# Will this change to a Trainium2 kernel pass its check?

The kernel runs 3 model parts in a row (unet, mamba780, pythia1b) on the 8 cores of one Trainium2 chip. It is written with Tile and Bass and kept as a source tree under src/, which a build step joins into one file. The check builds it, runs it in the instruction-level simulator with the race detector on, and compares the outputs with a reference. The source before the change passes.

## The change

~~~diff
--- a/src/schedule.py
+++ b/src/schedule.py
@@ -25,11 +25,13 @@
     conv.block1(k)
     load.late_dmas(k)
     after_gather(k, 0, k.act)
+    stream.issue_by(k.act, k.sem("w.c2"), unet.taps(k, 2, TAPS[2:])[0])
     prep.dmas(k)
     warm(k, 27, k.ps[7])
     conv.convolve1(k)
-    after_gather(k, 0, k.sp)
-    stream.issue(k, unet.L_C2, unet.taps(k, 2, TAPS) + q[:1])
+    after_gather(k, 0, k.sp, k.pool)
+    stream.issue_by(k.pool, k.sem("w.qkv"), pythia.attention(k, "v"))
+    stream.issue(k, unet.L_C2, unet.taps(k, 2, TAPS[:2]) + q[:1])
     conv.block2(k)
     after_sends(k, 1, k.sp, k.act)
     stream.issue(k, unet.L_K, key[:1] + q[1:] + key[1:])
@@ -42,7 +44,7 @@
     conv.block3(k)
     after_gather(k, 2, k.sp)
     first, later = mamba.loads(k)
-    stream.issue(k, mamba.L_U, first + pythia.early(k) + later)
+    stream.issue(k, mamba.L_U, first + pythia.early(k) + later + mamba.output_loads(k))
     after_gather(k, 2, k.pool)
     stream.issue_by(k.pool, k.sem("w.dt"), mamba.dt_loads(k))
     prep.columns(k, k.ps[7])
@@ -60,7 +62,7 @@
     p_prep.keys(k, range(3, 6), (k.ps[0], k.ps[1]), k.ps[7])
 def mamba_stream(k, y0):
     after_gather(k, 4, k.sp)
-    stream.issue(k, mamba.L_O, mamba.output_loads(k) + pythia.values(k) + pythia.up(k, 0) + pythia.up(k, 1))
+    stream.issue(k, pythia.L_VP, pythia.values(k) + pythia.up(k, 0) + pythia.up(k, 1))
     output.own_rows(k, y0)
 def mamba_layer(k, y0):
     b = k.ps
@@ -95,7 +97,7 @@
     k.pool.wait_ge(k.sem("mj.pe"), 6)
     rows.residual(k)
     output.send_rows(k, y0)
-    stream.issue_by(k.pool, k.sem("w.qkv"), pythia.attention(k, "kv"))
+    stream.issue_by(k.pool, k.sem("w.qkv"), pythia.attention(k, "k"))
     rows.repeat(k)
     k.pe.wait_ge(k.sem("mf.ac"), 16)
     ssd.link(k, b[7])
--- a/src/unet/conv.py
+++ b/src/unet/conv.py
@@ -5,6 +5,8 @@
 from src.unet.config import B1, B2, BA, CHUNKS, CUT, G1, G2, GA, POS, S1, S2, TAPS, ZERO
 from src.unet import load
 from src.unet.plan import L_C1, L_C2
+def ready(k, c, first):
+    return [loaded(k, first), loaded(k, first + 1), (k.sem(f"w.c{c}"), 48)]
 def convolve(k, c, w, ready, g, wide, fold, between=None):
     pe, cv = k.pe, k.sem("un.cv")
     def taps(chunks, a, b, begin, end):
@@ -54,8 +56,7 @@
     activate(k, 0, wide, fold, ACT.Silu)
     send(k, 0, "gA")
 def convolve1(k):
-    ready = [loaded(k, L_C1), loaded(k, L_C1 + 1), (k.sem("w.c1"), 48)]
-    convolve(k, 0, k.sb["wc1"], ready, k.sb["gA"], k.ps[4], k.ps[5], load.vectors)
+    convolve(k, 0, k.sb["wc1"], ready(k, 1, L_C1), k.sb["gA"], k.ps[4], k.ps[5], load.vectors)
 def block2(k):
     vec, v, cv = k.sb["vec"], k.dve, k.sem("un.cv")
     wide, fold = k.ps[4][:], k.ps[5][:, 0:128]
@@ -67,7 +68,7 @@
     activate(k, 1, wide, fold, ACT.Silu)
     send(k, 1, "gB")
 def convolve2(k):
-    convolve(k, 1, k.sb["wc2"], [loaded(k, L_C2 + n) for n in range(3)], k.sb["gB"], k.ps[2], k.ps[3])
+    convolve(k, 1, k.sb["wc2"], ready(k, 2, L_C2), k.sb["gB"], k.ps[2], k.ps[3])
 def block3(k):
     s, vec, v, cv, dv = k.sb, k.sb["vec"], k.dve, k.sem("un.cv"), k.sem("un.res")
     v.wait_ge(k.sem("un.h"), 2)
--- a/src/unet/plan.py
+++ b/src/unet/plan.py
@@ -54,8 +54,8 @@
     ("ptc", (P, 4, 512), BF, "MA", 12288),
     ("yT", (P, CHUNKS, 384), BF, "YT", 0),
 ]
-L_C1, L_C2, L_Q, L_K, L_QS, L_KS = 0, 2, 5, 6, 7, 8
-LOADS = 9
+L_C1, L_C2, L_Q, L_K, L_QS, L_KS = 0, 2, 4, 5, 6, 7
+LOADS = 8
 def _rows(dst, src):
     by = src.rearrange("(r q) n -> r q n", q=160)
     return [(dst[:, 0:8], src.rearrange("(r q) n -> q r n", q=160)[0:128])] + [(dst[:, 8 + h], by[:, 128 + h : 160 : 2]) for h in range(2)]
~~~

## Review

The diff moves one wc2 load from the stream queue to semaphore w.c2, issues part of the w.qkv loads earlier, moves mamba's output loads to an earlier stream call, and renumbers the L_ constants. This call asks where those semaphores, the L_ constants and issue_by appear across src/.

~~~text
$ grep -rnE 'w\.qkv|w\.c[12]|w\.dt|L_[A-Z0-9]+|LOADS|issue_by|def loaded|def issue' src
src/mamba/output.py:7:from src.mamba.plan import L_O
src/mamba/output.py:29:    pe.wait_ge(*loaded(k, L_O))
src/mamba/plan.py:5:from src.unet.plan import LOADS as UNET_LOADS
src/mamba/plan.py:33:FIRST = UNET_LOADS
src/mamba/plan.py:34:L_U, L_UX, L_BC, L_BCX, L_KP, L_Z, L_ZX, L_O = range(FIRST, FIRST + 8)
src/mamba/plan.py:35:LOADS = FIRST + 8
src/mamba/prep.py:6:from src.mamba.plan import L_BC, L_BCX, L_U, L_UX, L_Z, L_ZX, vectors
src/mamba/prep.py:69:    for eng, loads in ((k.dve, (L_U, L_UX, L_BC, L_BCX)), (k.act, (L_Z, L_ZX))):
src/mamba/prep.py:79:    v.wait_ge(k.sem("w.dt"), 16 * 6)
src/pythia/output.py:6:from src.pythia.plan import L_DN0, L_DN1, L_PO
src/pythia/output.py:16:    pe.wait_ge(ring(k, L_PO), TURN * (L_PO // RING + 1))
src/pythia/output.py:21:    for load in (L_DN0, L_DN1):
src/pythia/plan.py:3:from src.mamba.plan import L_KP, LOADS as MAMBA_LOADS
src/pythia/plan.py:20:L_VP, L_UP0, L_UP1, L_PO, L_DN0, L_DN1 = range(MAMBA_LOADS, MAMBA_LOADS + 6)
src/pythia/attention.py:4:from src.pythia.plan import L_VP
src/pythia/attention.py:50:    pe.wait_ge(ring(k, L_VP), TURN * (L_VP // RING + 1))
src/pythia/ffn.py:4:from src.pythia.plan import L_UP0, L_UP1
src/pythia/ffn.py:8:    for load in (L_UP0, L_UP1):
src/pythia/qkv.py:8:    pe.wait_ge(k.sem("w.qkv"), 16 * 3)
src/pythia/prep.py:5:from src.pythia.plan import L_KP
src/pythia/prep.py:32:    pe.wait_ge(ring(k, L_KP), TURN * (L_KP // RING + 1))
src/schedule.py:19:    stream.issue(k, unet.L_C1, unet.taps(k, 1, TAPS[:2]))
src/schedule.py:32:    stream.issue(k, unet.L_C2, unet.taps(k, 2, TAPS) + q[:1])
src/schedule.py:35:    stream.issue(k, unet.L_K, key[:1] + q[1:] + key[1:])
src/schedule.py:36:    stream.issue_by(k.act, k.sem("w.v"), unet.value(k))
src/schedule.py:37:    stream.issue_by(k.act, k.sem("w.o"), unet.out(k))
src/schedule.py:41:    stream.issue_by(k.pool, k.sem("w.qkv"), pythia.attention(k, "q"))
src/schedule.py:45:    stream.issue(k, mamba.L_U, first + pythia.early(k) + later)
src/schedule.py:47:    stream.issue_by(k.pool, k.sem("w.dt"), mamba.dt_loads(k))
src/schedule.py:63:    stream.issue(k, mamba.L_O, mamba.output_loads(k) + pythia.values(k) + pythia.up(k, 0) + pythia.up(k, 1))
src/schedule.py:98:    stream.issue_by(k.pool, k.sem("w.qkv"), pythia.attention(k, "kv"))
src/schedule.py:151:    stream.issue(k, pythia.L_PO, pythia.out(k) + pythia.down(k, 0) + pythia.down(k, 1))
src/schedule.py:229:        k.sp.wait_ge(*stream.loaded(k, pythia.L_DN1))
src/common/stream.py:5:def loaded(k, i):
src/common/stream.py:7:def issue(k, first, loads):
src/common/stream.py:14:def issue_by(eng, sem, parts):
src/unet/plan.py:57:L_C1, L_C2, L_Q, L_K, L_QS, L_KS = 0, 2, 5, 6, 7, 8
src/unet/plan.py:58:LOADS = 9
src/unet/conv.py:7:from src.unet.plan import L_C1, L_C2
src/unet/conv.py:57:    ready = [loaded(k, L_C1), loaded(k, L_C1 + 1), (k.sem("w.c1"), 48)]
(48 lines in all)
~~~

The grep showed w.qkv waited at pythia/qkv.py:8 for 48 and ring waits computed from L_ numbers in plans. Following stream.issue and issue_by from the diff: how does common/stream.py map a load number to a semaphore and count?

~~~text
$ cat -n src/common/stream.py | sed -n '1,40p'
1	RING = 8
2	TURN = 48
3	def ring(k, i):
4	    return k.sem(f"w{i % RING}")
5	def loaded(k, i):
6	    return ring(k, i), TURN * (i // RING + 1)
7	def issue(k, first, loads):
8	    for i, parts in enumerate(loads, first):
9	        assert len(parts) == 3
10	        if i >= RING:
11	            k.sp.wait_ge(ring(k, i), TURN * (i // RING))
12	        for dst, src in parts:
13	            k.sp.dma_start(out=dst, in_=src).then_inc(ring(k, i), 16)
14	def issue_by(eng, sem, parts):
15	    for dst, src in parts:
16	        eng.dma_start(out=dst, in_=src).then_inc(sem, 16)
~~~

The issue calls at schedule.py:19 to 98 stand between other calls whose order decides the hazards. Following the hunks: what stands before and after each moved load, and what does after_gather wait for?

~~~text
$ cat -n src/schedule.py | sed -n '1,78p'
1	from concourse import mybir
2	from src.common import arena, stream
3	from src.common.exchange import GAIN, PIECES, arrival, on_rank0_wait, sends_done
4	from src.common.kernel import BF
5	from src.common.warm import warm
6	from src.common.tables import EXP, GELU, SILU, SQRT, load_table
7	from src.mamba import conv as m_conv, decay, gate, norm, output as m_output, plan as mamba, prep, proj, rows, ssd
8	from src.pythia import attention as p_attention, ffn, norm as p_norm, output as p_output, plan as pythia, prep as p_prep, qkv as p_qkv
9	from src.unet import attention, conv, load, output, plan as unet
10	from src.unet.config import TAPS
11	def after_sends(k, n, *engs):
12	    for eng in engs:
13	        eng.wait_ge(k.sem(f"agl{n}"), PIECES)
14	def after_gather(k, n, *engs):
15	    for eng in engs:
16	        eng.wait_ge(arrival(k, n, "B"), 16 * (n // 2 + 1))
17	def unet_layer(k):
18	    load.dmas(k)
19	    stream.issue(k, unet.L_C1, unet.taps(k, 1, TAPS[:2]))
20	    q, key = unet.query_key(k, "q"), unet.query_key(k, "k")
21	    load.turn(k)
22	    prep.columns_begin(k)
23	    rows.squares_begin(k)
24	    prep.masks(k)
25	    conv.block1(k)
26	    load.late_dmas(k)
27	    after_gather(k, 0, k.act)
28	    prep.dmas(k)
29	    warm(k, 27, k.ps[7])
30	    conv.convolve1(k)
31	    after_gather(k, 0, k.sp)
32	    stream.issue(k, unet.L_C2, unet.taps(k, 2, TAPS) + q[:1])
33	    conv.block2(k)
34	    after_sends(k, 1, k.sp, k.act)
35	    stream.issue(k, unet.L_K, key[:1] + q[1:] + key[1:])
36	    stream.issue_by(k.act, k.sem("w.v"), unet.value(k))
37	    stream.issue_by(k.act, k.sem("w.o"), unet.out(k))
38	    warm(k, 25, k.ps[0])
39	    conv.convolve2(k)
40	    after_sends(k, 1, k.pool)
41	    stream.issue_by(k.pool, k.sem("w.qkv"), pythia.attention(k, "q"))
42	    conv.block3(k)
43	    after_gather(k, 2, k.sp)
44	    first, later = mamba.loads(k)
45	    stream.issue(k, mamba.L_U, first + pythia.early(k) + later)
46	    after_gather(k, 2, k.pool)
47	    stream.issue_by(k.pool, k.sem("w.dt"), mamba.dt_loads(k))
48	    prep.columns(k, k.ps[7])
49	    prep.diagonals(k)
50	    warm(k, 24, k.ps[5])
51	    attention.run(k, p_prep.dmas)
52	    conv.send(k, 3, "gB")
53	    k.pe.wait_ge(k.sem("un.h"), 8)
54	    p_prep.keys(k, range(0, 3), (k.ps[4], k.ps[5]), k.ps[7])
55	    prep.gains(k)
56	    warm(k, 3, k.ps[7])
57	    output.project(k)
58	    prep.late_gains(k)
59	    p_prep.columns(k, k.ps[6])
60	    p_prep.keys(k, range(3, 6), (k.ps[0], k.ps[1]), k.ps[7])
61	def mamba_stream(k, y0):
62	    after_gather(k, 4, k.sp)
63	    stream.issue(k, mamba.L_O, mamba.output_loads(k) + pythia.values(k) + pythia.up(k, 0) + pythia.up(k, 1))
64	    output.own_rows(k, y0)
65	def mamba_layer(k, y0):
66	    b = k.ps
67	    k.pe.wait_ge(k.sem("pk.ac"), 6)
68	    norm.squares(k)
69	    output.turn_rows(k, b[5])
70	    def aside(k):
71	        proj.dt(k, b[0])
72	        norm.sums(k, b[7])
73	    proj.first(k, (b[3], b[1], b[2]), aside)
74	    decay.steps(k, b[0])
75	    norm.spread(k, b[6])
76	    decay.cumulate(k, b[0])
77	    decay.fades(k, 0, b[7], "mn.dv", 1)
78	    decay.fades(k, 1, b[0], "md.dv", 8)
~~~

stream.py:4-13 maps load i to w{i%8}, count 48 per turn, each load needing three parts; schedule.py:62-63 held the L_O loads behind after_gather 4. Hazards to work: overlap of wc2, v and L_O destinations; renumbered rings; Act and Pool queue blocking. From the plan hunk: where do wc2 and its neighbours lie, and what do taps return?

~~~text
$ cat -n src/unet/plan.py | sed -n '1,80p'
1	from concourse import bass
2	from src.common.kernel import BF, F32, P
3	from src.unet.config import CHUNKS, MINE, POS
4	PLAN = [
5	    ("eye", (P, 128), F32, "CONST", 0),
6	    ("groups", (P, 512), BF, "CONST", 512),
7	    ("groups_f", (P, 512), F32, "UA", 14944),
8	    ("eye_bf", (P, 128), BF, "CONST", 2560),
9	    ("ones_bf", (P, 128), BF, "CONST", 2816),
10	    ("wc1", (P, CHUNKS, 3, MINE), BF, "UW", 0),
11	    ("wc2", (P, CHUNKS, 3, MINE), BF, "UW", 9600),
12	    ("wq", (P, CHUNKS, 192), BF, "UW", 19200),
13	    ("wk", (P, CHUNKS, 192), BF, "UW", 23040),
14	    ("wv", (P, CHUNKS, MINE), BF, "UW", 26880),
15	    ("wo", (P, CHUNKS, MINE), BF, "UW", 30080),
16	    ("gA", (P, CHUNKS, POS), BF, "UG", 0),
17	    ("gB", (P, CHUNKS, POS), BF, "UG", 10240),
18	    ("xt", (P, 4, MINE), BF, "UA", 0),
19	    ("x0", (P, 512), BF, "UA", 1280),
20	    ("x1", (P, 128), BF, "UA", 2304),
21	    ("xn0", (P, 512), F32, "UA", 2560),
22	    ("xn1", (P, 128), F32, "UA", 4608),
23	    ("h0", (P, 512), BF, "UA", 5120),
24	    ("h1", (P, 128), BF, "UA", 6144),
25	    ("vrow", (16, MINE), BF, "UA", 6400),
26	    ("vrow4", (16, 128), BF, "UA", 6720),
27	    ("vec", (P, 11, 2), F32, "UA", 6976),
28	    ("gn_st", (P, 12), F32, "UA", 7072),
29	    ("gn_mv", (P, 4), F32, "UA", 7136),
30	    ("gn_gm", (P, 4), F32, "UA", 7168),
31	    ("gn_hi", (P, 4), BF, "CONST", 1536),
32	    ("gn_lo", (P, 4), BF, "CONST", 1568),
33	    ("gn_ms", (P, 2), F32, "CONST", 1600),
34	    ("gn_sc", (P, 2), F32, "UA", 7200),
35	    ("gn_bi", (P, 2), F32, "UA", 7232),
36	    ("brow", (4, 128), BF, "UA", 7264),
37	    ("brv", (1, MINE), BF, "UA", 7520),
38	    ("bcol", (P, 4), F32, "UA", 7840),
39	    ("bvb", (P, MINE), F32, "UA", 7872),
40	    ("q0", (P, 512), BF, "UA", 8512),
41	    ("k0", (P, 512), BF, "UA", 9536),
42	    ("qs", (P, 256), BF, "UA", 10560),
43	    ("ks", (P, 512), BF, "UA", 11072),
44	    ("v0", (P, 4, MINE), BF, "UA", 12096),
45	    ("negm", (P, 3, 4), BF, "UA", 13376),
46	    ("mrow", (P, 512), BF, "UA", 13408),
47	    ("mrowc", (P, 256), BF, "UA", 14432),
48	    ("rec0", (P, 512), F32, "UA", 14944),
49	    ("rec1", (P, 128), F32, "UA", 16992),
50	    ("inv64", (P, 128), BF, "CONST", 3072),
51	    ("warm", (P, 512), BF, "MA", 26496),
52	    ("neghalf", (P, 128), F32, "CONST", 3456),
53	    ("pt", (P, 2, 4, 512), BF, "UG", 0),
54	    ("ptc", (P, 4, 512), BF, "MA", 12288),
55	    ("yT", (P, CHUNKS, 384), BF, "YT", 0),
56	]
57	L_C1, L_C2, L_Q, L_K, L_QS, L_KS = 0, 2, 5, 6, 7, 8
58	LOADS = 9
59	def _rows(dst, src):
60	    by = src.rearrange("(r q) n -> r q n", q=160)
61	    return [(dst[:, 0:8], src.rearrange("(r q) n -> q r n", q=160)[0:128])] + [(dst[:, 8 + h], by[:, 128 + h : 160 : 2]) for h in range(2)]
62	def taps(k, c, js):
63	    return [_rows(k.sb[f"wc{c}"][:, :, j], k.ins[f"unet_w_c{c}"][j]) for j in js]
64	def query_key(k, x):
65	    dst, src, odd = k.sb[f"w{x}"], k.ins[f"unet_w_{x}"], k.rank(k.sp) % 2
66	    return [_rows(dst[:, :, 0:128], src[:, bass.ds(odd * 192, 128)]), _rows(dst[:, :, 128:192], src[:, 128:192])]
67	def value(k):
68	    dst, src, odd = k.sb["wv"], k.ins["unet_w_v"], k.rank(k.act) % 2
69	    return _rows(dst[:, :, 0:128], src[:, bass.ds(odd * 192, 128)]) + _rows(dst[:, :, 128:160], src[:, bass.ds(odd * 32 + 128, 32)])
70	def out(k):
71	    src, wo = k.ins["unet_w_o"], k.sb["wo"]
72	    by = src.rearrange("(k q) n -> q k n", q=320)
73	    last = src.rearrange("(k q) n -> k q n", q=320)[:, 128:192].rearrange("k (x h) n -> k x (h n)", h=2)
74	    return [(wo[:, 0:8:2], by[0:128]), (wo[:, 1:8:2], by[192:320]), (wo[:, 8:10].rearrange("p h n -> p (h n)"), last)]
~~~

In the same diff mamba.output_loads moves to the fourth stream batch, the one that starts at L_U. From mamba/plan.py:34 in the first grep: where are their destinations placed, how many loads are there, and in which order do first, later and output_loads come?

~~~text
$ cat -n src/mamba/plan.py | sed -n '1,80p'
1	from concourse import bass
2	from src.common.arena import pack
3	from src.common.kernel import BF, F32, P
4	from src.mamba.config import BC, CH, CHUNKS, EXTRA, HEADS, LAST, MINE, ROWS, U, WIDTH
5	from src.unet.plan import LOADS as UNET_LOADS
6	KC = CHUNKS + EXTRA
7	PLAN = pack("CONST", 4096, [("tri", (P, 128), F32), ("ones_f", (P, 128), F32), ("mask4", (P, 512), BF), ("mask_f", (P, 512), F32)])
8	PLAN += pack("MW", 0, [("wub", (P, KC, WIDTH), BF), ("wz", (P, KC, MINE), BF), ("wdt", (P, KC, HEADS), BF)])
9	PLAN += pack("CONST", 1632, [("tri_bf", (P, 128), BF), ("dah", (P, 18), BF), ("dal", (P, 18), BF), ("gT24", (P, 3, 32), BF)])
10	PLAN += pack("MO", 0, [("wor", (P, 3, CH), BF)])
11	PLAN += pack("UG", 0, [("rx", (ROWS, 3, CH), BF), ("r24", (96, 2, CH), BF), ("link", (P, 384), BF), ("put2", (P, 2, 128), BF), ("pb", (P, 2, CH), BF),
12	                       ("ssg24", (LAST, 8), F32), ("ssr", (96, 8, 3), F32)])
13	PLAN += pack("UG", 9216, [("yb", (P, 3, 512), BF)])
14	PLAN += pack("UG", 15360, [("p24", (96, 512), BF)])
15	PLAN += pack("MA", 7680, [("rb", (P, 3, CH), BF)])
16	PLAN += pack("UA", 6400, [
17	    ("E", (P, 18, 128), BF), ("vald", (P, 3, MINE), BF), ("vald2", (P, 2, MINE), BF), ("S1", (P, MINE), BF), ("S2", (P, MINE), BF),
18	    ("ysum", (P, 2, MINE), F32)])
19	PLAN += pack("UA", 19456, [("wcol", (P, 10), BF), ("pick", (P, 80), BF)])
20	PLAN += pack("UA", 2560, [("xrow", (LAST, CH), BF), ("xres", (P, 12, LAST), BF)])
21	PLAN += pack("MA", 0, [("sq", (P, CHUNKS, 384), BF)])
22	PLAN += pack("MA", 0, [("sz", (P, 3, MINE), BF), ("mg", (P, 3, MINE), BF), ("gT", (P, 3, 384), BF), ("sqj", (P, MINE), BF)])
23	PLAN += pack("MA", 7680, [("Rb", (P, 384), F32), ("uS", (P, 5, 392), BF), ("valT", (P, 3, 384), BF), ("putT", (P, 384), BF), ("getT", (P, 384), BF)])
24	PLAN += pack("MA", 16992, [
25	    ("dg", (P, 20, 128), BF), ("dskip", (P, 3, 128), BF), ("mvrow", (17, 128), BF), ("trow", (4, 640), BF), ("brow3", (1, 18), BF),
26	    ("gcol", (P, 17), F32), ("tapc", (P, 20), F32), ("b18", (P, 18), F32), ("skc", (P, 3), F32), ("rst", (P, 3), F32),
27	    ("dx", (P, 18), F32), ("dl", (P, 18), F32), ("dt", (P, 18), F32), ("da", (P, 18), F32), ("na", (P, 6), F32), ("nrl", (P, 18), F32),
28	    ("tot", (P, 18), F32), ("er", (P, 18), F32), ("de", (P, 18), F32), ("et", (P, 18), F32), ("ssq", (P, 3), F32),
29	    ("rs", (96, 3), F32), ("rs24", (24, 1), F32), ("pickx", (P, 80), F32),
30	    ("f2", (P, 12), F32), ("f3", (P, 6), F32)])
31	PLAN += pack("UG", 12288, [("pb2", (P, CH), BF)])
32	PLAN += pack("MA", 16992, [("rxs", (96, 3, 512), BF), ("vald3", (P, MINE), BF)])
33	FIRST = UNET_LOADS
34	L_U, L_UX, L_BC, L_BCX, L_KP, L_Z, L_ZX, L_O = range(FIRST, FIRST + 8)
35	LOADS = FIRST + 8
36	def _rows(dst, src):
37	    by = src.rearrange("(r q) n -> r q n", q=160)
38	    return [(dst[:, 0:8], src.rearrange("(r q) n -> q r n", q=160)[0:128])] + [(dst[:, 8 + h], by[:, 128 + h : 160 : 2]) for h in range(2)]
39	def _extra(dst, src):
40	    last = src[1408:1440].rearrange("(c h) n -> c h n", h=2)
41	    return [(dst[:, 10], src[1280:1408]), (dst[0:96, 11], src[1440:1536]), (dst[0:16, 12:14], last)]
42	def loads(k):
43	    wub, w = k.sb["wub"], {x: k.ins[f"mamba780_w_{x}"] for x in "zu"}
44	    mine = w["u"][:, bass.ds(k.rank(k.sp) * MINE, MINE)]
45	    out = []
46	    for dst, src in ((wub[:, :, U:BC], mine), (wub[:, :, BC:WIDTH], w["u"][:, 3072:3328]), (k.sb["wz"], w["z"])):
47	        out += [_rows(dst, src[0:1280]), _extra(dst, src)]
48	    return out[:4], out[4:]
49	def dt_loads(k):
50	    dst, src = k.sb["wdt"], k.ins["mamba780_w_dt"]
51	    return _rows(dst, src[0:1280]) + _extra(dst, src)
52	def output_loads(k):
53	    by = k.ins["mamba780_w_o"].rearrange("(m p) n -> p m n", p=128)
54	    return [[(k.sb["wor"][:, m], by[:, m]) for m in range(3)]]
55	def vectors(k):
56	    s, ins = k.sb, {x: k.ins[f"mamba780_{x}"] for x in ("g_a", "taps", "dt_bias", "a_log", "skip", "g_o")}
57	    g, r = ins["g_a"], s["mvrow"]
58	    by = g[0:1280].rearrange("(r q) -> r q", q=160)
59	    out = [(r[0:8, :], by[:, 0:128], False)]
60	    out += [(r[8 + h : 9 + h, :].rearrange("o (r c) -> o r c", r=8), by[:, 128 + h : 160 : 2].unsqueeze(0), True) for h in range(2)]
61	    out += [(r[10:11, :], g[1280:1408].unsqueeze(0), False), (r[11:12, 0:96], g[1440:1536].unsqueeze(0), False)]
62	    out += [(r[12 + h : 13 + h, 0:16], g[1408 + h : 1440 : 2].unsqueeze(0), True) for h in range(2)]
63	    out += [(r[14:17, :], ins["g_o"].rearrange("(m p) -> m p", p=128), False)]
64	    mine = ins["taps"][:, bass.ds(k.rank(k.act) * MINE, MINE)]
65	    out += [(s["trow"][:, 0:384], mine, False), (s["trow"][:, 384:640], ins["taps"][:, 3072:3328], False)]
66	    return out + [(s["brow3"][:, 6 * i : 6 * i + 6], ins[x].unsqueeze(0), False) for i, x in enumerate(("dt_bias", "a_log", "skip"))]
~~~

The diff calls pythia.attention with v and with k instead of kv, at an earlier place for v. From pythia/plan.py:20 in the first grep: what does attention return for each letter, and where does the v weight lie?

~~~text
$ cat -n src/pythia/plan.py | sed -n '1,80p'
1	from src.common.arena import pack
2	from src.common.kernel import BF, F32, P
3	from src.mamba.plan import L_KP, LOADS as MAMBA_LOADS
4	from src.pythia.config import CHUNKS, HEAD, NROWS, OWN, TOK, UP
5	PLAN = pack("PK", 0, [("kT", (P, 2, TOK, 128), BF), ("pwq", (P, CHUNKS, HEAD), BF), ("pwk", (P, CHUNKS, HEAD), BF), ("pwv", (P, CHUNKS, HEAD), BF),
6	                      ("vp", (P, TOK, HEAD), BF)])
7	PLAN += pack("MA", 0, [("kp", (P, TOK, HEAD), BF)])
8	PLAN += pack("UW", 0, [("wup", (P, CHUNKS, 128 * UP), BF)])
9	PLAN += [("wdown", (P, UP, 2048), BF, "MW", 0), ("pwo", (P, 2, 2048), BF, "MW", 32768)]
10	PLAN += pack("SPARE", 3584, [("prow", (NROWS, 128), BF), ("pcol", (P, NROWS), F32), ("rot", (64, 64), BF)])
11	PLAN += pack("UA", 1280, [("y2row", (TOK, 2048), BF)])
12	PLAN += pack("UA", 6400, [
13	    ("xT", (P, CHUNKS, TOK), BF), ("ha", (P, CHUNKS, TOK), BF), ("hm", (P, CHUNKS, TOK), BF), ("pgain", (P, 4, CHUNKS, TOK), BF), ("pt1", (P, CHUNKS, TOK), BF),
14	    ("xf", (P, OWN, TOK), F32), ("xsq", (P, OWN, TOK), BF), ("xh", (P, OWN, TOK), BF), ("rsb", (P, TOK), F32), ("lnm", (P, TOK), F32), ("lnr", (P, TOK), F32),
15	    ("dgs", (TOK, TOK), F32), ("qk", (P, 2, 2, TOK), BF), ("vT", (P, 2, TOK), F32), ("prod", (P, 2, TOK), F32), ("sS", (P, TOK), F32),
16	    ("pe1", (TOK, 130), BF), ("pT", (P, TOK), BF), ("dg2", (TOK, 2, TOK), F32), ("rp", (P, 2, TOK), F32), ("mixT", (P, 2, TOK), BF),
17	    ("upb", (P, UP, TOK), F32), ("hid", (P, UP, TOK), BF), ("eye8", (P, 128), BF)])
18	PLAN += pack("MA", 0, [("rv", (P, 8, 2 * TOK), F32), ("po", (P, CHUNKS, TOK), F32), ("ysl", (P, 2, TOK), F32),
19	                          ("y2s", (TOK, HEAD), BF), ("smx", (TOK, 4), F32)])
20	L_VP, L_UP0, L_UP1, L_PO, L_DN0, L_DN1 = range(MAMBA_LOADS, MAMBA_LOADS + 6)
21	def _thirds(dst, src, cuts):
22	    return [(dst[:, a:b], src[:, a:b]) for a, b in zip(cuts, cuts[1:])]
23	def _rows(x):
24	    return x.rearrange("(k p) n -> p k n", p=128)
25	def early(k):
26	    past = k.ins["pythia1b_k_past"].rearrange("b o s e -> s (b o) e")
27	    return [_thirds(k.sb["kp"], past, (0, 8, 16, 24))]
28	def attention(k, names):
29	    return [(k.sb[f"pw{x}"][:], _rows(k.ins[f"pythia1b_w_{x}"])) for x in names]
30	def values(k):
31	    return [_thirds(k.sb["vp"], k.ins["pythia1b_v_past"].rearrange("b o s e -> s (b o) e"), (0, 8, 16, 24))]
32	def up(k, half):
33	    cuts = (0, 3, 6, 8) if half == 0 else (8, 11, 14, 16)
34	    return [_thirds(k.sb["wup"], _rows(k.ins["pythia1b_w_up"]), cuts)]
35	def down(k, half):
36	    cuts = (0, 2, 3, 4) if half == 0 else (4, 6, 7, 8)
37	    return [_thirds(k.sb["wdown"], _rows(k.ins["pythia1b_w_down"]), cuts)]
38	def out(k):
39	    o, w = _rows(k.ins["pythia1b_w_o"]), k.sb["pwo"]
40	    return [[(w[:, 0], o[:, 0]), (w[:, 1, 0:1024], o[:, 1, 0:1024]), (w[:, 1, 1024:2048], o[:, 1, 1024:2048])]]
~~~

The plans showed wor in MO, pwv in PK, wc2 at UW 9600 and old L_O as load 16, new as 15. Following after_gather and the arenas MO and PK: where are these arenas based, and who are arrival's waiters and incrementers?

~~~text
$ grep -rnE 'arrival|"MO"|"PK"|"SPARE"|def pack|"CONST"|"UG":|"MW":|agl|\.clear|sem_clear|BASE|def on_rank0_wait|def sends_done' src
src/mamba/proj.py:1:from src.common.exchange import arrival
src/mamba/proj.py:13:        k.pe.wait_ge(arrival(k, GATHER, piece), value)
src/mamba/norm.py:1:from src.common.exchange import arrival
src/mamba/norm.py:10:            eng.wait_ge(arrival(k, GATHER, piece), value)
src/mamba/plan.py:7:PLAN = pack("CONST", 4096, [("tri", (P, 128), F32), ("ones_f", (P, 128), F32), ("mask4", (P, 512), BF), ("mask_f", (P, 512), F32)])
src/mamba/plan.py:9:PLAN += pack("CONST", 1632, [("tri_bf", (P, 128), BF), ("dah", (P, 18), BF), ("dal", (P, 18), BF), ("gT24", (P, 3, 32), BF)])
src/mamba/plan.py:10:PLAN += pack("MO", 0, [("wor", (P, 3, CH), BF)])
src/pythia/plan.py:5:PLAN = pack("PK", 0, [("kT", (P, 2, TOK, 128), BF), ("pwq", (P, CHUNKS, HEAD), BF), ("pwk", (P, CHUNKS, HEAD), BF), ("pwv", (P, CHUNKS, HEAD), BF),
src/pythia/plan.py:10:PLAN += pack("SPARE", 3584, [("prow", (NROWS, 128), BF), ("pcol", (P, NROWS), F32), ("rot", (64, 64), BF)])
src/schedule.py:3:from src.common.exchange import GAIN, PIECES, arrival, on_rank0_wait, sends_done
src/schedule.py:13:        eng.wait_ge(k.sem(f"agl{n}"), PIECES)
src/schedule.py:16:        eng.wait_ge(arrival(k, n, "B"), 16 * (n // 2 + 1))
src/schedule.py:208:        k.pool.wait_ge(k.sem(f"agl{n}"), PIECES)
src/common/arena.py:3:BASE, END = 16640, 229344
src/common/arena.py:5:START, _at = {}, BASE
src/common/arena.py:10:def pack(region, byte, tensors):
src/common/project.py:1:from src.common.exchange import arrival
src/common/project.py:10:    k.pe.wait_ge(arrival(k, n, "A"), value)
src/common/project.py:15:    k.pe.wait_ge(arrival(k, n, "F"), 2 * value)
src/common/project.py:18:    k.pe.wait_ge(arrival(k, n, "B"), value)
src/common/exchange.py:8:def arrival(k, n, piece):
src/common/exchange.py:13:    local = k.sem(f"agl{n}")
src/common/exchange.py:15:        to_all(k, buf[:, 0:8, a:b], wide[:, a:b], "R p t -> S p R t", arrival(k, n, piece), local)
src/common/exchange.py:20:        to_all(k, buf[:, 8 + h, 0:width], fold[h : 32 * js : 2, :], "R (j c) t -> S (R c) (j t)", arrival(k, n, "F"), local, j=js)
src/common/exchange.py:38:def on_rank0_wait(k, sem, value, ready):
src/common/exchange.py:45:def sends_done(k, calls):
src/unet/plan.py:5:    ("eye", (P, 128), F32, "CONST", 0),
src/unet/plan.py:6:    ("groups", (P, 512), BF, "CONST", 512),
src/unet/plan.py:8:    ("eye_bf", (P, 128), BF, "CONST", 2560),
src/unet/plan.py:9:    ("ones_bf", (P, 128), BF, "CONST", 2816),
src/unet/plan.py:31:    ("gn_hi", (P, 4), BF, "CONST", 1536),
src/unet/plan.py:32:    ("gn_lo", (P, 4), BF, "CONST", 1568),
src/unet/plan.py:33:    ("gn_ms", (P, 2), F32, "CONST", 1600),
src/unet/plan.py:50:    ("inv64", (P, 128), BF, "CONST", 3072),
src/unet/plan.py:52:    ("neghalf", (P, 128), F32, "CONST", 3456),
src/unet/conv.py:1:from src.common.exchange import PIECES, arrival, gather160
src/unet/conv.py:18:    pe.wait_ge(arrival(k, c, "A"), 16)
src/unet/conv.py:20:    pe.wait_ge(arrival(k, c, "F"), 32)
src/unet/conv.py:22:    pe.wait_ge(arrival(k, c, "B"), 16)
src/unet/conv.py:36:        a.wait_ge(k.sem(f"agl{n - 1}"), PIECES)
(41 lines in all)
~~~

The schedule imports arrival, PIECES and sends_done from common/exchange.py at line 3. For the wait of Pool on gather 0 that the diff adds: which engine sends, what increments the arrival semaphore, and what keeps gather 2 from meeting that wait?

~~~text
$ cat -n src/common/exchange.py | sed -n '1,80p'
1	from concourse.replica_groups import get_cc_xor_peer_info
2	from src.common.kernel import CORES
3	PIECES = 64
4	def to_all(k, dst, src, pattern, arrived, local, **sizes):
5	    return k.pool.remote_dma_broadcast_einops(dst, src, remote_sem=arrived, local_sem=local, repeat=pattern, sizes=sizes or None)
6	def deal(k, dst, src, pattern, arrived, local):
7	    return k.pool.remote_dma_broadcast_einops(dst, src, remote_sem=arrived, local_sem=local, rearrange=pattern)
8	def arrival(k, n, piece):
9	    return k.sem(f"ag{n % 2}{piece}")
10	def gather160(k, n, buf, wide, fold, cut, sem, value):
11	    width = wide.shape[1]
12	    js = width // 128
13	    local = k.sem(f"agl{n}")
14	    def straight(piece, a, b):
15	        to_all(k, buf[:, 0:8, a:b], wide[:, a:b], "R p t -> S p R t", arrival(k, n, piece), local)
16	    k.pool.wait_ge(sem, value - 1)
17	    straight("A", 0, cut)
18	    k.pool.wait_ge(sem, value)
19	    for h in range(2):
20	        to_all(k, buf[:, 8 + h, 0:width], fold[h : 32 * js : 2, :], "R (j c) t -> S (R c) (j t)", arrival(k, n, "F"), local, j=js)
21	    straight("B", cut, width)
22	def engines(rank):
23	    mask = get_cc_xor_peer_info(rank, rank).peer_dma_mask
24	    return [e for e in range(16) if mask >> e & 1]
25	GAIN = sum(len(engines(r)) for r in range(1, CORES))
26	def to_rank0(k, moves, sem):
27	    for arm in k.pool.switch_core_id(n=128):
28	        r = arm.logical % CORES
29	        if r == 0:
30	            k.pool.nop()
31	            continue
32	        peer = get_cc_xor_peer_info(arm.logical, r)
33	        assert peer.peer_dma_mask == sum(1 << e for e in engines(r))
34	        todo = moves(r)
35	        for i, (dst, src) in enumerate(todo):
36	            mask = sum(1 << e for e in engines(r)[i :: len(todo)])
37	            k.pool.remote_dma(dst, src, k.sem(sem), k.sem("p2p"), peer.peer_pid, peer.peer_routing_id, mask)
38	def on_rank0_wait(k, sem, value, ready):
39	    for arm in k.pool.switch_core_id(n=128):
40	        if arm.logical % CORES == 0:
41	            k.pool.wait_ge(k.sem(sem), value)
42	        else:
43	            k.pool.nop()
44	    k.pool.nop().then_inc(k.sem(ready), 1)
45	def sends_done(k, calls):
46	    for arm in k.pool.switch_core_id(n=128):
47	        r = arm.logical % CORES
48	        if r:
49	            k.pool.wait_ge(k.sem("p2p"), calls * len(engines(r)))
50	        else:
51	            k.pool.nop()
~~~

The diff replaces the ready list of convolve2 by two ring waits and w.c2 at 48, and adds a module function ready beside a parameter ready. From the conv.py hunk: which wait stands before which tap, and who sends or uses Act?

~~~text
$ cat -n src/unet/conv.py | sed -n '1,80p'
1	from src.common.exchange import PIECES, arrival, gather160
2	from src.common.groupnorm import DVE_STEPS, combine, moments, moments_both
3	from src.common.kernel import ACT, ALU, BF
4	from src.common.stream import loaded
5	from src.unet.config import B1, B2, BA, CHUNKS, CUT, G1, G2, GA, POS, S1, S2, TAPS, ZERO
6	from src.unet import load
7	from src.unet.plan import L_C1, L_C2
8	def convolve(k, c, w, ready, g, wide, fold, between=None):
9	    pe, cv = k.pe, k.sem("un.cv")
10	    def taps(chunks, a, b, begin, end):
11	        for n, j in enumerate(TAPS):
12	            lo, hi = max(a, 1 - j), min(b, POS + 1 - j)
13	            pe.wait_ge(*ready[n])
14	            for ch in chunks:
15	                mm = pe.matmul(wide[:, lo:hi], w[:, ch, j, 0:128], g[:, ch, lo + j - 1 : hi + j - 1], start=(begin and n + ch == 0),
16	                               stop=(end and n == 2 and ch == 7), skip_group_check=True)
17	        return mm
18	    pe.wait_ge(arrival(k, c, "A"), 16)
19	    taps(range(8), 0, CUT - 1, True, False)
20	    pe.wait_ge(arrival(k, c, "F"), 32)
21	    taps((8, 9), 0, POS, False, False)
22	    pe.wait_ge(arrival(k, c, "B"), 16)
23	    taps(range(8), CUT - 1, POS, False, True).then_inc(cv, 1)
24	    if between:
25	        between(k)
26	    for n, j in enumerate(TAPS):
27	        for ch in range(CHUNKS):
28	            for q in range(4):
29	                lo, hi = max(128 * q, 1 - j), min(128 * q + 128, POS + 1 - j)
30	                mm = pe.matmul(fold[32 * q : 32 * q + 32, lo - 128 * q : hi - 128 * q], w[:, ch, j, 128:160], g[:, ch, lo + j - 1 : hi + j - 1],
31	                               start=(n + ch == 0), stop=(n == 2 and ch == CHUNKS - 1), tile_position=(0, 32 * q))
32	    mm.then_inc(cv, 1)
33	def activate(k, n, src0, src1, func):
34	    s, a, h = k.sb, k.act, k.sem("un.h")
35	    if n:
36	        a.wait_ge(k.sem(f"agl{n - 1}"), PIECES)
37	    a.wait_ge(k.sem("gn.dv"), DVE_STEPS * n + 19)
38	    a.activation(s["h0"][:], src0, func, bias=s["gn_bi"][:, 0:1], scale=s["gn_sc"][:, 0:1]).then_inc(h, 1)
39	    a.wait_ge(k.sem("gn.dv"), DVE_STEPS * n + 20)
40	    a.activation(s["h1"][:], src1, func, bias=s["gn_bi"][:, 1:2], scale=s["gn_sc"][:, 1:2]).then_inc(h, 1)
41	def send(k, n, buf):
42	    gather160(k, n, k.sb[buf], k.sb["h0"][:], k.sb["h1"], CUT, k.sem("un.h"), 2 * n + 2)
43	def block1(k):
44	    s, vec, v, a = k.sb, k.sb["vec"], k.dve, k.act
45	    wide, fold = k.ps[0][:].bitcast(BF)[:, 0:512], k.ps[1][:].bitcast(BF)[:, 0:128]
46	    v.wait_ge(k.sem("in.pe"), 1)
47	    k.pe.wait_ge(k.sem("in.grp"), 1)
48	    moments_both(k, 0, wide, fold)
49	    load.first_vectors(k)
50	    combine(k, 0, vec[:, G1], vec[:, B1], vec[:, ZERO])
51	    a.wait_ge(k.sem("gn.dv"), 2)
52	    a.copy(s["x0"][:], wide)
53	    a.copy(s["x1"][:], fold)
54	    activate(k, 0, wide, fold, ACT.Silu)
55	    send(k, 0, "gA")
56	def convolve1(k):
57	    ready = [loaded(k, L_C1), loaded(k, L_C1 + 1), (k.sem("w.c1"), 48)]
58	    convolve(k, 0, k.sb["wc1"], ready, k.sb["gA"], k.ps[4], k.ps[5], load.vectors)
59	def block2(k):
60	    vec, v, cv = k.sb["vec"], k.dve, k.sem("un.cv")
61	    wide, fold = k.ps[4][:], k.ps[5][:, 0:128]
62	    v.wait_ge(k.sem("in.dv"), 9)
63	    for a, src in enumerate((wide, fold)):
64	        v.wait_ge(cv, 1 + a)
65	        moments(k, 1, a, src, vec[:, S1])
66	    combine(k, 1, vec[:, G2], vec[:, B2], vec[:, S1])
67	    activate(k, 1, wide, fold, ACT.Silu)
68	    send(k, 1, "gB")
69	def convolve2(k):
70	    convolve(k, 1, k.sb["wc2"], [loaded(k, L_C2 + n) for n in range(3)], k.sb["gB"], k.ps[2], k.ps[3])
71	def block3(k):
72	    s, vec, v, cv, dv = k.sb, k.sb["vec"], k.dve, k.sem("un.cv"), k.sem("un.res")
73	    v.wait_ge(k.sem("un.h"), 2)
74	    for a, (out, bank, x) in enumerate((("xn0", k.ps[2][:], "x0"), ("xn1", k.ps[3][:, 0:128], "x1"))):
75	        v.wait_ge(cv, 3 + a)
76	        v.scalar_tensor_tensor(s[out][:], bank, vec[:, S2, a : a + 1], s[x][:], ALU.add, ALU.add).then_inc(dv, 1)
77	        v.wait_ge(dv, 1 + a)
78	        moments(k, 2, a, s[out][:], vec[:, ZERO])
79	    combine(k, 2, vec[:, GA], vec[:, BA], vec[:, ZERO])
80	    activate(k, 2, s["xn0"][:], s["xn1"][:], ACT.Identity)
~~~

conv.py:13 waits ready[n] in TAPS order, matching rings 2 and 3 plus w.c2. exchange.py:4-22 sends from Pool, and arrival is shared by n and n+2. The bases of MO and PK remain open. From arena.py:3-10 in the grep: do MO and PK overlap a region of other tensors?

~~~text
$ cat -n src/common/arena.py | sed -n '1,40p'
1	from contextlib import contextmanager
2	from src.common.kernel import BF, F32, P
3	BASE, END = 16640, 229344
4	SIZES = dict(CONST=8192, UW=33280, UG=23040, UA=19968, MO=9216, PK=49152, MA=27648, MW=29696, YT=7680, SPARE=4832)
5	START, _at = {}, BASE
6	for _name, _size in SIZES.items():
7	    START[_name] = _at
8	    _at += _size
9	assert _at <= END and not any(x % 256 for x in START.values()), START
10	def pack(region, byte, tensors):
11	    rows = []
12	    for name, shape, dtype in tensors:
13	        size = 2 if dtype == BF else 4
14	        for n in shape[1:]:
15	            size *= n
16	        rows.append((name, shape, dtype, region, byte))
17	        byte += (size + 31) // 32 * 32
18	    assert byte <= SIZES[region], (region, name, byte)
19	    return rows
20	def place(k, plan):
21	    for name, shape, dtype, region, byte in plan:
22	        k.sb[name] = k.nc.alloc_sbuf_tensor_at(name, list(shape), dtype, offset=START[region] + byte)
23	def banks(k):
24	    for i in range(8):
25	        k.ps[i] = k.nc.alloc_psum_tensor(f"bank{i}", [P, 512], F32)
26	@contextmanager
27	def section(k, name, ready=(), engines=("pe", "act", "dve", "pool", "sp")):
28	    k.sb.touched, k.ps.touched, done = frozenset(), frozenset(), {}
29	    with k.tc.tile_critical(name=name, done=done):
30	        yield
31	        tiles = [t[:] for t in (*(k.sb[n] for n in sorted(k.sb.touched)), *(k.ps[i] for i in sorted(k.ps.touched)))]
32	        for e in engines:
33	            fin = k.sem(f"{name}.{e}")
34	            getattr(k, e).nop().then_inc(fin, 1)
35	            done[(fin, 1)] = tiles
36	        for sem, tensors in ready:
37	            done[(k.sem(sem), 1)] = [t[:] for t in tensors]
~~~

The first grep showed 40 of 48 lines, so consumers of L_Q to L_KS and the w.c1 issuer were not shown, and BASE leaves open what lies below the arenas. In src/unet: who waits on rings, semaphores w.c1, w.v and w.o, and which engine starts DMAs?

~~~text
$ grep -rnE 'L_(Q|K|QS|KS)\b|loaded|w\.c|"w\.|dma_start|TAPS =|CUT =|CHUNKS =|issue_by' src/unet
src/unet/config.py:3:CHUNKS = 10
src/unet/config.py:4:CUT = 256
src/unet/config.py:5:TAPS = (1, 0, 2)
src/unet/output.py:8:    k.pe.wait_ge(k.sem("w.o"), 16 * 3)
src/unet/output.py:28:    k.sp.dma_start(out=rows_view(dram)[:, :, 0:MINE], in_=k.sb["xt"][:]).then_inc(k.sem("un.own"), 16)
src/unet/plan.py:57:L_C1, L_C2, L_Q, L_K, L_QS, L_KS = 0, 2, 5, 6, 7, 8
src/unet/conv.py:4:from src.common.stream import loaded
src/unet/conv.py:57:    ready = [loaded(k, L_C1), loaded(k, L_C1 + 1), (k.sem("w.c1"), 48)]
src/unet/conv.py:70:    convolve(k, 1, k.sb["wc2"], [loaded(k, L_C2 + n) for n in range(3)], k.sb["gB"], k.ps[2], k.ps[3])
src/unet/load.py:3:from src.common.stream import issue_by
src/unet/load.py:13:    k.act.dma_start(out=s["eye"][:], in_=table[:, 0:128]).then_inc(ld, 16)
src/unet/load.py:15:    k.sp.dma_start(out=s["xt"][:], in_=ins["unet_x"].rearrange("(i p) c -> p i c", p=128)).then_inc(ld, 16)
src/unet/load.py:16:    k.sp.dma_start(out=s["groups_f"][:], in_=table[:, 128:640]).then_inc(k.sem("in.g"), 16)
src/unet/load.py:18:        k.act.dma_start(out=s["vrow"][i : i + 1, :], in_=ins[f"unet_{name}"].unsqueeze(0)).then_inc(k.sem("in.v1"), 16)
src/unet/load.py:20:    issue_by(k.act, k.sem("w.c1"), taps(k, 1, TAPS[2:])[0])
src/unet/load.py:28:        k.act.dma_start(out=s["vrow"][i : i + 1, :], in_=row).then_inc(lv, 16)
src/unet/load.py:32:        k.act.dma_start(out=s["brow"][2 * i : 2 * i + 1, :], in_=row[:, bass.ds(odd * 192, 128)]).then_inc(lv, 16)
src/unet/load.py:34:            k.act.dma_start(out=s["brow"][2 * i + 1 : 2 * i + 2, half : half + 64], in_=row[:, 128:192]).then_inc(lv, 16)
src/unet/load.py:36:    k.act.dma_start(out=s["brv"][:, 0:128], in_=row[:, bass.ds(odd * 192, 128)]).then_inc(lv, 16)
src/unet/load.py:37:    k.act.dma_start(out=s["brv"][:, 128:160], in_=row[:, bass.ds(odd * 32 + 128, 32)]).then_inc(lv, 16)
src/unet/qkv.py:3:from src.common.stream import loaded
src/unet/qkv.py:5:from src.unet.plan import L_K, L_KS, L_Q, L_QS
src/unet/qkv.py:8:    k.pe.wait_ge(*loaded(k, L_Q))
src/unet/qkv.py:9:    k.pe.wait_ge(*loaded(k, L_K))
src/unet/qkv.py:14:    k.pe.wait_ge(*loaded(k, L_QS))
src/unet/qkv.py:22:    k.pe.wait_ge(*loaded(k, L_KS))
src/unet/qkv.py:30:    k.pe.wait_ge(k.sem("w.v"), 16 * 6)
~~~

arena.py:4-8 stacks the regions without overlap; unet/qkv.py:8-22 waits through loaded with the named numbers, and line 30 waits on w.v. Open remain how k.sem makes the new name w.c2, and which sections hold the moved loads. In src/: how is sem defined, and where do sections open and place tensors?

~~~text
$ grep -rnE 'def sem\b|alloc_semaphore|section\(|touched|_sems|"w[0-9]"|unet_layer\(|mamba_stream\(|mamba_layer\(|"(wor|pwv|vp|wup)"|arena\.place' src
src/mamba/output.py:33:            mm = pe.matmul(bank[32 * n : 32 * n + 32, :], s["gT24"][:, m], s["wor"][:, m, 512 * n : 512 * n + 512], start=(m == 0), stop=(m == 2),
src/mamba/rows.py:44:        mm = pe.matmul(bank[:], s["gT"][:, m, 128 * i : 128 * i + 128], s["wor"][:, m, 512 * n : 512 * n + 512], start=(m == 0), stop=(m == 2))
src/mamba/plan.py:10:PLAN += pack("MO", 0, [("wor", (P, 3, CH), BF)])
src/mamba/plan.py:54:    return [[(k.sb["wor"][:, m], by[:, m]) for m in range(3)]]
src/pythia/plan.py:5:PLAN = pack("PK", 0, [("kT", (P, 2, TOK, 128), BF), ("pwq", (P, CHUNKS, HEAD), BF), ("pwk", (P, CHUNKS, HEAD), BF), ("pwv", (P, CHUNKS, HEAD), BF),
src/pythia/plan.py:6:                      ("vp", (P, TOK, HEAD), BF)])
src/pythia/plan.py:8:PLAN += pack("UW", 0, [("wup", (P, CHUNKS, 128 * UP), BF)])
src/pythia/plan.py:31:    return [_thirds(k.sb["vp"], k.ins["pythia1b_v_past"].rearrange("b o s e -> s (b o) e"), (0, 8, 16, 24))]
src/pythia/plan.py:34:    return [_thirds(k.sb["wup"], _rows(k.ins["pythia1b_w_up"]), cuts)]
src/pythia/attention.py:53:            mm = pe.matmul(bank[:, TOK * m + b : TOK * m + b + 1], s["vp"][:, b, 128 * m : 128 * m + 128], s["pT"][:, b : b + 1],
src/pythia/ffn.py:12:            mm = pe.matmul(bank[:, TOK * j : TOK * j + TOK], s["wup"][:, ch, 128 * j : 128 * j + 128], s["hm"][:, ch], start=(ch == 0), stop=(ch == 15))
src/pythia/qkv.py:3:WEIGHTS = ("pwq", "pwk", "pwv")
src/schedule.py:17:def unet_layer(k):
src/schedule.py:61:def mamba_stream(k, y0):
src/schedule.py:65:def mamba_layer(k, y0):
src/schedule.py:216:    arena.place(k, unet.PLAN)
src/schedule.py:217:    arena.place(k, mamba.PLAN)
src/schedule.py:218:    arena.place(k, pythia.PLAN)
src/schedule.py:222:    with arena.section(k, "unet"):
src/schedule.py:223:        unet_layer(k)
src/schedule.py:224:    with arena.section(k, "mamba", [("y0.ok", [y0]), *((f"y1.{j}", [y1[j]]) for j in range(3))]):
src/schedule.py:225:        mamba_stream(k, y0)
src/schedule.py:226:        mamba_layer(k, y0)
src/common/arena.py:27:def section(k, name, ready=(), engines=("pe", "act", "dve", "pool", "sp")):
src/common/arena.py:28:    k.sb.touched, k.ps.touched, done = frozenset(), frozenset(), {}
src/common/arena.py:31:        tiles = [t[:] for t in (*(k.sb[n] for n in sorted(k.sb.touched)), *(k.ps[i] for i in sorted(k.ps.touched)))]
src/common/kernel.py:9:    touched = frozenset()
src/common/kernel.py:11:        self.touched = self.touched | {name}
src/common/kernel.py:20:    def sem(self, name):
src/common/kernel.py:22:            self.sems[name] = self.tc.alloc_semaphore(name.replace(".", "_"))
~~~

The last grep showed schedule.py:222-226 runs sections unet then mamba, and kernel.py:20-22 creates semaphores by name. Wor is in region MO, which mamba/plan.py:10 places alone. Not read: the detector's rules, the order of rows.py:44 after output.py:29, and p_prep. Does the changed kernel pass?

## Verdict

1. The change moves the third tap of wc2 from the SP stream to Act under w.c2, loads pwv earlier on Pool, moves wor into the unet section, and renumbers the loads from L_Q on.
2. Numbers: the second stream call issues 2, 3 and q[0] as 4; L_K starts at 5; unet ends at 7. Mamba issues 8-11, kp at 12, 13-14, wor at 15; L_VP is 16. These match the plans, and stream.py:10-11 waits for the previous turn of each ring.
3. Taps: TAPS is (1, 0, 2); conv.py:13 waits ready[n], so rings 2 and 3 and w.c2 at 48 (three parts of 16) guard the same taps.
4. w.qkv: q, v and k each add 16, and pythia/qkv.py:8 waits for the total of 48, so the order does not matter.
5. Memory, the heaviest risk: arena.py:4-8 makes regions disjoint. MO holds wor; PK packs kT, the three weights and vp side by side, so the early writes of wor and pwv hit no other tensor. The wup load keeps its gather 4 wait.
6. Blocking: Pool sends gather 0 in block1 before its new wait on gather 0, and precedes the gather 1 send, which orders the wait before gather 2 increments. SP waits for ring 7 at 48 before wor, met by load 7.
7. Open: the wait ahead of rows.py:44 was not read; its order is unchanged, so a failure is unlikely.

Forecast: passes.

## The check

~~~text
tile_stack_unet_mamba780_pythia1b.py: 39 modules, 1897 lines
Relative error of output 0 in the simulator: 2.766e-03
Relative error of output 1 in the simulator: 4.553e-03
Relative error of output 2 in the simulator: 5.439e-03
1 passed
~~~

## What the pass rests on

The run passed with relative errors 2.766e-03, 4.553e-03 and 5.439e-03, without showing why. The third tap of wc2 now comes through Act and w.c2, and conv.py waits ready[n] before each tap. Does taking the w.c2 wait from convolve2 alone make the check fail, and with which message?

The wait of PE on w.c2 at 48 orders the three Act DMAs that write the third tap of wc2 before the matmuls of convolve2 that read it. The patch gives the third tap the ring wait of the second tap, which SP's loads meet and which says nothing of the Act transfers. Without w.c2 nothing that was read orders these writes before the PE reads, so the race detector should report a RaceCondition on wc2, even if the transfers, issued before convolve1, have likely landed.

~~~diff
--- a/src/unet/conv.py
+++ b/src/unet/conv.py
@@ -68,7 +68,7 @@
     activate(k, 1, wide, fold, ACT.Silu)
     send(k, 1, "gB")
 def convolve2(k):
-    convolve(k, 1, k.sb["wc2"], ready(k, 2, L_C2), k.sb["gB"], k.ps[2], k.ps[3])
+    convolve(k, 1, k.sb["wc2"], ready(k, 2, L_C2)[:2] + [loaded(k, L_C2 + 1)], k.sb["gB"], k.ps[2], k.ps[3])
 def block3(k):
     s, vec, v, cv, dv = k.sb, k.sb["vec"], k.dve, k.sem("un.cv"), k.sem("un.res")
     v.wait_ge(k.sem("un.h"), 2)
~~~

A data race: the race detector likely raises RaceCondition on wc2, between an Act DMA write of the third tap and a PE matmul read in convolve2. The build should still accept the kernel.

~~~text
tile_stack_unet_mamba780_pythia1b.py: 39 modules, 1897 lines
E   concourse.bass_interp.WorkerRaceCondition: Worker process crashed during simulation: 1 (exit code 1), 3 (exit code 1), 4 (exit code 1), 5 (exit code 1), 6 (exit code 1), 7 (exit code 1), 8 (exit code 1)
E   Worker 1 raised bass_rust.RaceCondition: Single-core race (core 0)
E   READ(timed_kernel/wc2_100) without proper synchronization with prior op WRITE(timed_kernel/wc2_100) that updates w_c2 to 16, but this READ only waited on w_c2 >= 0. The prior op is SDMA packets on HWDGE queue of Activation (qActDynamicHW) engines 0,1,2,3,4,5,6,7,8,9,10,11,12,13,14,15 (#22 on engine 0).
E   Prior Instruction I-386 : ACT DMACopy wait:S[ag0B]>=16 out=[dt.bfloat16@timed_kernel/wc2_100_set+320:[[4800, 128], [480, 8], [1, 160]]] in=[dt.bfloat16@unet_w_c2_set+409600:[[160, 128], [25600, 8], [1, 160]]] queue=qActDynamicHW mode=Copy oob_is_err=True cce_op=AluOpType.bypass single_packet=False ant_dge_precooked=True  update:S[w_c2]+=16 layer=timed_kernel
E   Current Instruction I-772 :  PE Matmult wait:S[w3]>=48 out=[dt.float32@bank2_set:[[512, 128], [1, 255]]] in=[dt.bfloat16@timed_kernel/gB_106_set+1:[[5120, 128], [1, 255]], dt.bfloat16@timed_kernel/wc2_100_set+320:[[4800, 128], [1, 128]]] start_tensor_calc=False stop_tensor_calc=False tile_size=(128, 128) tile_position=(0, 0)  layer=timed_kernel
E   Prior WRITE AP: PhysicalAccessPattern(ap=[[4800, 128], [480, 8], [1, 160]], offset=320, dtype=dt.bfloat16, dynamic_ap_info=None, memref='timed_kernel/wc2_100', memsetref='timed_kernel/wc2_100_set', shape_register=None, bass_ap=None)
E   Current READ AP: PhysicalAccessPattern(ap=[[4800, 128], [1, 128]], offset=320, dtype=dt.bfloat16, dynamic_ap_info=None, memref='timed_kernel/wc2_100', memsetref='timed_kernel/wc2_100_set', shape_register=None, bass_ap=None)
E   Shadow view of prior WRITE:226
E   Shadow view of current READ:531
E   Prior Instruction Traceback:
E     File "test_sim_stack_unet_mamba780_pythia1b.py", line 1161, in test_tile_stack_unet_mamba780_pythia1b
E       _rtest()
E     File "test_sim_stack_unet_mamba780_pythia1b.py", line 867, in test_tile_stack_unet_mamba780_pythia1b
E       _ret = tile_stack_unet_mamba780_pythia1b_kernel(tc, ins, outs)
E     File "src/main.py:9, in tile_stack_unet_mamba780_pythia1b_kernel
E       schedule__run(common_kernel__Kernel(tc, ins, outs))
E     File "src/schedule.py:225, in schedule__run
E       schedule__unet_layer(k)
E     File "src/schedule.py:28, in schedule__unet_layer
E       common_stream__issue_by(k.act, k.sem("w.c2"), unet_plan__taps(k, 2, unet_config__TAPS[2:])[0])
E     File "src/common/stream.py:16, in common_stream__issue_by
E       eng.dma_start(out=dst, in_=src).then_inc(sem, 16)
E   Current Instruction Traceback:
E     File "test_sim_stack_unet_mamba780_pythia1b.py", line 1161, in test_tile_stack_unet_mamba780_pythia1b
E       _rtest()
E     File "test_sim_stack_unet_mamba780_pythia1b.py", line 867, in test_tile_stack_unet_mamba780_pythia1b
E       _ret = tile_stack_unet_mamba780_pythia1b_kernel(tc, ins, outs)
E     File "src/main.py:9, in tile_stack_unet_mamba780_pythia1b_kernel
E       schedule__run(common_kernel__Kernel(tc, ins, outs))
E     File "src/schedule.py:225, in schedule__run
E       schedule__unet_layer(k)
E     File "src/schedule.py:41, in schedule__unet_layer
E       unet_conv__convolve2(k)
E     File "src/unet/conv.py:71, in unet_conv__convolve2
E       unet_conv__convolve(k, 1, k.sb["wc2"], unet_conv__ready(k, 2, unet_plan__L_C2)[:2] + [common_stream__loaded(k, unet_plan__L_C2 + 1)], k.sb["gB"], k.ps[2], k.ps[3])
E     File "src/unet/conv.py:21, in unet_conv__convolve
E       taps(range(8), 0, unet_config__CUT - 1, True, False)
E     File "src/unet/conv.py:17, in taps
E       mm = pe.matmul(wide[:, lo:hi], w[:, ch, j, 0:128], g[:, ch, lo + j - 1 : hi + j - 1], start=(begin and n + ch == 0),
E   caused by RuntimeError: in instruction I-772: OpDebugInfo(OpDebugInfoData { op_name: None, tensorizer_id: None, filename: Some("tile_stack_unet_mamba780_pythia1b.py"), lineno: Some(1552), bass_funcname: Some("unet_conv__convolve.<locals>.taps"), kernel_name: Some("test_tile_stack_unet_mamba780_pythia1b:timed_kernel"), 
E   (The other workers' errors are in this exception's `raised`, and on stderr.)
1 failed
~~~

## Why

In the changed kernel, Act's queue writes the third tap of wc2 in three transfers that each add 16 to w.c2, and in src/unet/conv.py PE waits for rings w2 and w3 and for w.c2 at 48 before the matching taps. That kernel passed. With the w.c2 wait of convolve2 replaced by a second wait on w3, worker 1 raised RaceCondition: the PE matmul's read of wc2 had waited only for w_c2 >= 0 after the Act write. The runs do not isolate the renumbering or the earlier loads of wor and pwv. In these runs, the PE reads of a convolution tap held where PE waited on the semaphore that the tap's own transfers increment, and failed where it waited on another load's ring instead.

Read before the verdict: src/common/stream.py:1-40, src/schedule.py:1-78, src/unet/plan.py:1-80, src/mamba/plan.py:1-80, src/pythia/plan.py:1-80, src/common/exchange.py:1-80, src/unet/conv.py:1-80, src/common/arena.py:1-40.
